# Will this change to a Trainium2 kernel pass its check?

The kernel runs 3 model parts in a row (switch, bloom560, glmedge) on the 8 cores of one Trainium2 chip. It is written with Tile and Bass and kept as a source tree under src/, which a build step joins into one file. The check builds it, runs it in the instruction-level simulator with the race detector on, and compares the outputs with a reference. The source before the change passes.

## The change

~~~diff
--- a/src/bloom/inputs.py
+++ b/src/bloom/inputs.py
@@ -1,13 +1,12 @@
 from src.bloom.config import D, KQ, MASKED, NEW, SPAN, TAIL
 from src.common.kinds import ALU, F32, P, bcast, rows
-from src.common.linear import accumulate
-from src.common.stream import Load, matrix, on_all_partitions
+from src.common.linear import accumulate, evacuate
+from src.common.stream import Load, matrix
 BL_LOADS = [
     Load("bl_wo", "experts", matrix("bloom560_w_o"), 4),
     Load("bl_up", "experts", matrix("bloom560_w_up"), 2),
-    Load("bl_bo", "bl.qkv", on_all_partitions("bloom560_b_o", D), 1),
-    Load("bl_bdown", "bl.qkv", on_all_partitions("bloom560_b_down", D), 1),
-    Load("bl_down", "bl.qkv", matrix("bloom560_w_down"), 4),
+    Load("bl_down", "bl.qkv", matrix("bloom560_w_down"), 4, (0, 12)),
+    Load("bl_down", "bl.proj", matrix("bloom560_w_down"), 4, (12, 16)),
 ]
 def clear_folded(env, b):
     for key, slot in (("tail", "bl_tail"), ("ga", "bl_ga"), ("ba", "bl_ba")):
@@ -27,6 +26,18 @@
         v = b[name]
         load(f"bloom560_{name[0]}_a", 1, v[:, 0, :], v[:, 1, :])
     env.w.group([tail] + [b[n] for n in ("wq", "wk", "wv", "ga", "ba")], dmas)
+def load_rows(env, b):
+    b["rows"] = env.sb("bl_rows")
+    env.w.group([b["rows"]], [(b["rows"][0:1, i, :], rows(env.ins[f"bloom560_b_{name}"], 0, [[D, 1], [1, D]]))
+                              for i, name in enumerate(("o", "down"))])
+def spread_rows(env, b):
+    for i, name in enumerate(("bo", "bdown")):
+        b[name] = env.sb("bl_" + name)
+        for n, on in ((0, "act"), (1, "dve")):
+            part = slice(n * 512, (n + 1) * 512)
+            ps = env.ps("low", [P, 512], F32)
+            accumulate(env, ps[:], [(env.consts.ones[0:1, :], b["rows"][0:1, i, part])])
+            evacuate(env, b[name][:, part], ps[:], on)
 def fold(env, b):
     nc = env.nc
     ps = env.ps("low", [P, 4], F32)
--- a/src/bloom/mlp.py
+++ b/src/bloom/mlp.py
@@ -26,15 +26,15 @@
         env.nc.scalar.copy(out=b["theirs"][theirs, part], in_=bank[theirs, 0:512])
         env.nc.vector.tensor_tensor(out=b["x2"][own, part], in0=bank[own, 0:512], in1=b["x2"][own, part], op=ALU.add)
     return use
-def swap(b, odd, ns):
+def swap(b, odd, n):
     own, theirs = (slice(0, HALF), slice(HALF, P))[::1 if odd else -1]
-    parts = [slice(n * 512, (n + 1) * 512) for n in ns]
-    b["link"].to_peer([(b["from"][own, part], b["theirs"][theirs, part]) for part in parts])
+    part = slice(n * 512, (n + 1) * 512)
+    return b["link"].to_peer(b["from"][own, part], b["theirs"][theirs, part])
 def finish(env, b, odd, n):
     own, part = slice(0, HALF) if odd else slice(HALF, P), slice(n * 512, (n + 1) * 512)
     return env.nc.vector.tensor_tensor(out=b["y1"][own, part], in0=b["x2"][own, part], in1=b["from"][own, part], op=ALU.add)
 def odd_tokens(env, b):
-    b["hid"], b["theirs"], b["turn"] = env.sb("bl_hid"), env.sb("bl_theirs"), 0
+    b["hid"], b["theirs"], b["y1"], b["turn"] = env.sb("bl_hid"), env.sb("bl_theirs"), env.sb("bl_y1"), 0
     env.w.open("bl.hot", env.arrived(b["pair"][:, 1]))
     tiles = iter(range(2 * KH))
     def folds(f, at):
@@ -51,23 +51,28 @@
         folds(f, {9: "dve", 11: "act", 13: "dve", 15: "act"})
     for n in range(2):
         use = sums(env, b, True, n)
-        for on in ("dve", "act", "dve") if n == 0 else ("act", "dve", "act"):
-            fold(env, next(tiles), on)
+        fold(env, next(tiles), "act" if n else "dve")
+        fold(env, next(tiles), "dve" if n else "act")
+        if n:
+            finish(env, b, True, 0)
+        fold(env, next(tiles), "act" if n else "dve")
         use()
+        if n == 0:
+            b["link"].run(swap(b, True, 0))
     assert not [*tiles]
-    swap(b, True, (0, 1))
-def even_tokens(env, b):
-    b["y1"] = env.sb("bl_y1")
+    b["link"].run(swap(b, True, 1), odd_half(env, b, 0))
+def odd_half(env, b, n):
+    part = slice(n * 512, (n + 1) * 512)
+    return b["link"].to_all(env.g["all"][:, part], b["y1"][0:HALF, part], [0, 1])
+def even_tokens(env, b, home):
     for f in range(AHEAD, KF):
         up(env, b, f, of_both(b, False), lambda h: h[:, 2:4, :][:, ::-1, :])
         if f == AHEAD:
-            for n in range(2):
-                finish(env, b, True, n)
+            finish(env, b, True, 1)
     env.nc.scalar.preload_act_table_set(EXP_LN)
-    mine = b["y1"][0:HALF, :]
-    b["odd_home"] = b["link"].from_ranks(env.g["all"][:], mine, [0, 1], b["every"][0:HALF, :, :])
+    b["link"].run(odd_half(env, b, 1), home("odd"))
     return sums(env, b, False, 0)
 def last_sums(env, b):
     sums(env, b, False, 1)()
-    swap(b, False, [1])
+    b["link"].run(swap(b, False, 1))
 
--- a/src/bloom/norm.py
+++ b/src/bloom/norm.py
@@ -35,7 +35,7 @@
 def residual(env, t, b):
     x = b["x"] = env.sb("bl_x")
     for to, n in ((0, 768), (768, 256)):
-        env.nc.gpsimd.tensor_tensor(out=x[:, to:to + n], in0=t["y0"][:, 0:n], in1=env.w["bl_bo"][:, 0, to:to + n], op=ALU.add)
+        env.nc.gpsimd.tensor_tensor(out=x[:, to:to + n], in0=t["y0"][:, 0:n], in1=b["bo"][:, to:to + n], op=ALU.add)
 def second_norm(env, row, x, out):
     gain, bias = env.vec["bloom560_g_m"], env.vec["bloom560_b_m"]
     row.close()
--- a/src/bloom/output.py
+++ b/src/bloom/output.py
@@ -1,18 +1,22 @@
 from src.bloom.mlp import HALF, finish
 from src.common.kinds import P
 from src.common.order import by_place
+def parts(env, b):
+    (odd, _), (even, _) = by_place(env.outs[1], "i r d")
+    return {"odd": (b["every"][0:HALF, :, :], b["y1"][0:HALF, :], odd)} | {
+        n: (b["every"][HALF:P, :, cols], b["y1"][HALF:P, cols], even[:, :, cols])
+        for n, cols in enumerate((slice(0, 512), slice(512, 1024)))}
+def home(env, b, part):
+    every, mine, _ = parts(env, b)[part]
+    return b["link"].home(part, every, mine)
 def early(env, b):
     finish(env, b, False, 0)
-    b["even_home"] = b["link"].home(b["every"][HALF:P, :, 0:512], b["y1"][HALF:P, 0:512])
+    b["link"].run(home(env, b, 0))
 def store_early(env, b):
-    (odd, _), (even, _) = by_place(env.outs[1], "i r d")
-    b["link"].store([(b["odd_home"], odd), (b["even_home"], even[:, :, 0:512])])
+    b["link"].store([(part, *parts(env, b)[part][::2]) for part in ("odd", 0)])
 def last(env, b, g):
     finish(env, b, False, 1)
-    (_, _), (even, _) = by_place(env.outs[1], "i r d")
-    rest = b["every"][HALF:P, :, 512:1024]
-    b["link"].last_home([
-        (g["y"][:, :, :], g["sum"][:], env.outs[2][:, :].rearrange("t (r n) -> t r n", r=8)),
-        (rest, b["y1"][HALF:P, 512:1024], even[:, :, 512:1024])])
+    b["link"].last_home([(g["y"][:, :, :], g["sum"][:], env.outs[2][:, :].rearrange("t (r n) -> t r n", r=8)),
+                         parts(env, b)[1]])
     b["link"].close()
 
--- a/src/bloom/plan.py
+++ b/src/bloom/plan.py
@@ -18,8 +18,9 @@
     Slot("bl_slope", (2,), "sw.qkv", "bl.attn", "f32"),
     Slot("bl_gap_raw", (SPAN,), "sw.qkv", "sw.attn", "i32"),
     Slot("bl_bias", (2, SPAN), "sw.qkv", "bl.attn", "f32"),
-    Slot("bl_bo", (1, D), "bl.qkv", "bl.proj"),
-    Slot("bl_bdown", (1, D), "bl.qkv", "bl.proj"),
+    Slot("bl_rows", (2, D), "sw.proj", "bl.norm", parts=1),
+    Slot("bl_bo", (D,), "bl.norm", "bl.proj"),
+    Slot("bl_bdown", (D,), "bl.norm", "bl.proj"),
     Slot("bl_x", (D,), "bl.qkv", "bl.proj", "f32"),
     Slot("bl_stats", (4, 6), "sw.combine", "bl.proj", "f32"),
     Slot("bl_agg", (2,), "sw.combine", "bl.proj", "f32"),
@@ -36,7 +37,7 @@
     Slot("bl_hid", (KF, 256), "bl.hot", "bl.last"),
     Slot("bl_theirs", (D,), "bl.hot", "gl.out"),
     Slot("bl_from", (D,), "bl.proj", "gl.out"),
-    Slot("bl_y1", (D,), "bl.cold", "gl.out"),
+    Slot("bl_y1", (D,), "bl.hot", "gl.out"),
     Slot("bl_y1_every", (8, D), "bl.proj", "gl.out"),
 ]
 
--- a/src/bloom/project.py
+++ b/src/bloom/project.py
@@ -7,7 +7,7 @@
     b["pair"], b["from"], b["every"] = env.sb("bl_pair"), env.sb("bl_from"), env.sb("bl_y1_every")
     env.nc.gpsimd.memset(b["every"][64:128, :, 512:1024], 0.0)
     b["link"] = Link(env, [b["pair"][:, 1].rearrange("p k t -> p (k t)"), b["from"][:], g["all"][:], g["parts"][:, :, :],
-                           b["every"][:, :, :], g["y"][:, :, :]], 11)
+                           b["every"][:, :, :], g["y"][:, :, :]], 12)
 def project_out(env, b):
     nc = env.nc
     x2, row = env.sb("bl_x2"), RowStats(env)
@@ -28,6 +28,6 @@
     keep_warm(env, 4, "wide")
     nc.scalar.preload_act_table(ACT.Gelu_apprx_tanh)
     mine, theirs = (b["pair"][:, who].rearrange("p k t -> p (k t)") for who in range(2))
-    b["link"].to_peer([(theirs, mine)])
-    nc.gpsimd.tensor_tensor(out=x2[:], in0=x2[:], in1=env.w["bl_bdown"][:, 0, :], op=ALU.add)
+    b["link"].run(b["link"].to_peer(theirs, mine))
+    nc.gpsimd.tensor_tensor(out=x2[:], in0=x2[:], in1=b["bdown"][:], op=ALU.add)
 
--- a/src/common/consts.py
+++ b/src/common/consts.py
@@ -14,8 +14,8 @@
         make_identity(nc, self.ident[:])
         self.warm = env.sb("c_warm")
         nc.vector.memset(self.warm[:], 0.0)
-        self.one = env.sb("c_one")
-        nc.vector.memset(self.one[:], 1.0)
+        self.ones = env.sb("c_ones")
+        nc.vector.memset(self.ones[:], 1.0)
     def select(self, name, cols, fill, keep, op, base, step, down):
         env, nc = self.env, self.env.nc
         tile = env.sb(name)
--- a/src/common/exchange.py
+++ b/src/common/exchange.py
@@ -19,39 +19,41 @@
     def __init__(self, env, buffers, count):
         self.env, self.guard = env, directed(env, buffers, count)
         self.cc = self.guard.__enter__()
-        self.sems = list(self.cc.sems)
+        self.sems, self.homes = list(self.cc.sems), {}
     def close(self):
         assert not self.sems
         self.guard.__exit__(None, None, None)
     def take(self, count=1):
         taken, self.sems = self.sems[:count], self.sems[count:]
+        assert len(taken) == count, "open the link with more semaphores"
         return taken
-    def to_peer(self, sends):
-        sems = self.take(len(sends))
+    def run(self, *steps):
         for arm in arms(self.env):
+            for send, _ in steps:
+                send(arm)
+        for _, behind in steps:
+            behind()
+    def to_peer(self, dst, src):
+        (sem,) = self.take()
+        def send(arm):
             peer, mask = peer_of(arm)
-            for sem, (dst, src) in zip(sems, sends):
-                self.cc.remote_dma(dst, src, remote_sem=sem, pid=peer.pnc, routing_id=peer.rid, dma_engine_mask=mask)
-        for sem, (dst, _) in zip(sems, sends):
-            self.cc.wait_inc(sem, 16, acquire=[dst])
-    def from_ranks(self, dst, src, senders, every):
-        recv, home = self.take(2)
+            self.cc.remote_dma(dst, src, remote_sem=sem, pid=peer.pnc, routing_id=peer.rid, dma_engine_mask=mask)
+        return send, lambda: self.cc.wait_inc(sem, 16, acquire=[dst])
+    def to_all(self, dst, src, senders):
+        (sem,) = self.take()
         rows = src.shape[0]
-        for arm in arms(self.env):
+        def send(arm):
             if rank_of(arm) in senders:
                 first = senders.index(rank_of(arm)) * rows
-                self.cc.remote_dma_fused(fan_out(arm, recv, dst[first:first + rows], src))
-            self.to_root(arm, home, every, src)
-        self.cc.wait_inc(recv, len(senders) * FAN_ENGINES, acquire=[dst])
-        return home, every
+                self.cc.remote_dma_fused(fan_out(arm, sem, dst[first:first + rows], src))
+        return send, lambda: self.cc.wait_inc(sem, len(senders) * FAN_ENGINES, acquire=[dst])
+    def home(self, key, every, mine):
+        (sem,) = self.take()
+        self.homes[key] = sem
+        return lambda arm: self.to_root(arm, sem, every, mine), lambda: None
     def all_to_all(self, dst, src, pattern):
         (sem,) = self.take()
         self.cc.wait_inc(sem, self.cc.remote_dma_broadcast_einops(dst, src, remote_sem=sem, rearrange=pattern), acquire=[dst])
-    def home(self, every, mine):
-        (sem,) = self.take()
-        for arm in arms(self.env):
-            self.to_root(arm, sem, every, mine)
-        return sem, every
     def to_root(self, arm, sem, every, mine):
         root, mask = reach(arm, 0)
         self.cc.remote_dma(every[:, rank_of(arm), :], mine, remote_sem=sem, pid=root.pnc, routing_id=root.rid,
@@ -59,8 +61,8 @@
     def store(self, stores):
         for arm in arms(self.env):
             if not rank_of(arm):
-                for (sem, every), out in stores:
-                    self.cc.wait_inc(sem, sum(engines_between(r, 0) for r in range(8)), acquire=[every])
+                for key, every, out in stores:
+                    self.cc.wait_inc(self.homes[key], sum(engines_between(r, 0) for r in range(8)), acquire=[every])
                     self.env.nc.gpsimd.dma_start(out=out, in_=every)
     def last_home(self, sends):
         sems = self.take(len(sends))
--- a/src/common/plan.py
+++ b/src/common/plan.py
@@ -5,7 +5,7 @@
     Slot("c_mirror", (128,), "sw.norm", "sw.attn"),
     Slot("c_natural", (128,), "sw.qkv", "bl.norm"),
     Slot("c_placed", (128,), "sw.qkv", "bl.attn"),
-    Slot("c_one", (1,), "sw.norm", "gl.out"),
+    Slot("c_ones", (128,), "sw.norm", "bl.norm"),
     Slot("c_note", (1,), "sw.norm", "gl.out", bufs=2),
     Slot("c_warm", (512,), "sw.norm", "gl.out"),
     Slot("c_before", (128,), "sw.norm", "sw.combine"),
--- a/src/common/stream.py
+++ b/src/common/stream.py
@@ -1,6 +1,6 @@
 from dataclasses import dataclass
 from typing import Callable
-from src.common.kinds import P, rows
+from src.common.kinds import P
 from src.common.order import after
 RING = 6
 @dataclass
@@ -16,8 +16,6 @@
         w = w[:, :] if tile is None else w[tile, :, :]
         return w.rearrange("(k p) c -> p k c", p=P)
     return source
-def on_all_partitions(name, width):
-    return lambda env: rows(env.ins[name], 0, [[0, P], [width, 1], [1, width]])
 class Stream:
     def __init__(self, env, loads):
         self.env, self.loads, self.tiles, self.turn = env, loads, {}, 0
--- a/src/glm/inputs.py
+++ b/src/glm/inputs.py
@@ -1,7 +1,9 @@
 from src.common.stream import Load, matrix
 GL_LOADS = [
     Load("gl_gate", "bl.qkv", matrix("glmedge_w_gate"), 4),
-    Load("gl_up", "bl.proj", matrix("glmedge_w_up"), 4),
-    Load("gl_down", "bl.hot", matrix("glmedge_w_down"), 2),
+    Load("gl_up", "bl.proj", matrix("glmedge_w_up"), 4, (0, 8)),
+    Load("gl_up", "bl.hot", matrix("glmedge_w_up"), 4, (8, 16)),
+    Load("gl_down", "bl.hot", matrix("glmedge_w_down"), 2, (0, 4)),
+    Load("gl_down", "gl.hidden", matrix("glmedge_w_down"), 2, (4, 6)),
 ]
 
--- a/src/glm/prep.py
+++ b/src/glm/prep.py
@@ -7,7 +7,9 @@
     g["ht"] = [env.sb(f"gl_ht{half}") for half in range(2)]
     for half, on in ((0, "dve"), (1, "act")):
         flipped = transpose_blocks(env, "low" if half else "mid", g["all"][:, half * 512:(half + 1) * 512], 4)
-        evacuate(env, g["ht"][half][:], flipped[:], on)
+        copied = evacuate(env, g["ht"][half][:], flipped[:], on)
+        if half == 0:
+            env.w.open("gl.hidden", copied)
 def scales(env, g):
     sums = env.sb("gl_sums")
     for half, on in ((0, "dve"), (1, "act")):
--- a/src/schedule.py
+++ b/src/schedule.py
@@ -74,6 +74,7 @@
     sw_combine.output(env, t, first, bl_norm.watch_first(env, t))
 def while_tokens_travel(env):
     sw_route.turn_pickers(env, env.t)
+    bl_inputs.load_rows(env, env.b)
     keep_warm(env, 10)
     bl_inputs.fold(env, env.b)
 def bloom(env):
@@ -81,7 +82,8 @@
     env.enter("bl.norm")
     bl_norm.first_norm(env, t, b)
     bl_qkv.share(env, b)
-    keep_warm(env, 22)
+    bl_inputs.spread_rows(env, b)
+    keep_warm(env, 18)
     env.enter("bl.qkv")
     rest_of_v = bl_qkv.project(env, b)
     bl_norm.residual(env, t, b)
@@ -97,13 +99,13 @@
     env.enter("bl.hot")
     bl_mlp.odd_tokens(env, b)
     env.enter("bl.cold")
-    b["use"] = bl_mlp.even_tokens(env, b)
+    b["use"] = bl_mlp.even_tokens(env, b, lambda part: bl_output.home(env, b, part))
 def glm(env):
     b, g = env.b, env.g
     env.enter("gl.hidden")
     gl_prep.turn(env, g)
     b["use"]()
-    bl_mlp.swap(b, False, [0])
+    b["link"].run(bl_mlp.swap(b, False, 0))
     gl_prep.scales(env, g)
     env.t["store_y0"]()
     bl_output.early(env, b)
~~~

## Review

No result precedes this one. The change moves tile lifetimes, sends and semaphores in src/common/exchange.py and the plans. Which files and functions exist in src/, and how long is each?

~~~text
$ wc -l src/*
    1 src/NAME
   32 src/bloom/attend.py
   11 src/bloom/config.py
   56 src/bloom/inputs.py
   72 src/bloom/mlp.py
   50 src/bloom/norm.py
   17 src/bloom/output.py
   41 src/bloom/plan.py
   32 src/bloom/project.py
   51 src/bloom/qkv.py
  206 src/build.py
   64 src/common/arena.py
  115 src/common/attention.py
   50 src/common/consts.py
   36 src/common/env.py
  101 src/common/exchange.py
   15 src/common/kinds.py
   32 src/common/linear.py
   17 src/common/norms.py
   10 src/common/order.py
   68 src/common/pipe.py
   30 src/common/plan.py
   18 src/common/routes.py
   43 src/common/stream.py
   12 src/common/transpose.py
   29 src/common/vectors.py
    9 src/glm/config.py
   17 src/glm/down.py
    9 src/glm/fold.py
   26 src/glm/hidden.py
    6 src/glm/inputs.py
   14 src/glm/output.py
   20 src/glm/plan.py
   17 src/glm/prep.py
   15 src/main.py
  119 src/schedule.py
   33 src/switch/attend.py
   18 src/switch/combine.py
   14 src/switch/config.py
   73 src/switch/experts.py
   45 src/switch/inputs.py
   55 src/switch/plan.py
   21 src/switch/project.py
   63 src/switch/qkv.py
   56 src/switch/route.py
 1839 total
~~~

The listing showed 1839 lines, with placement likely in src/common/arena.py. How does src/common/arena.py place slots, and does it reject overlapping ones?

~~~text
$ cat -n src/common/arena.py | sed -n '1,64p'
1	from dataclasses import dataclass
2	from math import prod
3	from concourse import mybir
4	from src.common.kinds import BF16, F32, P
5	SBUF_BYTES = 212_863 // 32 * 32
6	SIZE = {"bf16": 2, "f32": 4, "i32": 4}
7	BANKS = {"wide": (0, 2, 2), "mid": (4, 1, 2), "low": (6, 1, 2)}
8	BANK_BYTES = 2048
9	@dataclass
10	class Slot:
11	    name: str
12	    shape: tuple
13	    first: str
14	    last: str
15	    dtype: str = "bf16"
16	    bufs: int = 1
17	    parts: int = P
18	    @property
19	    def bytes(self):
20	        return -(-prod(self.shape) * SIZE[self.dtype] // 32) * 32
21	def place(slots, order):
22	    at = {stage: i for i, stage in enumerate(order)}
23	    spans = {s.name: (at[s.first], at[s.last]) for s in slots}
24	    assert len(spans) == len(slots), "two slots have one name"
25	    placed, offsets = [], {}
26	    for s in sorted(slots, key=lambda s: (spans[s.name][0] - spans[s.name][1], -s.bytes * s.bufs)):
27	        a, b = spans[s.name]
28	        taken = sorted((o, o + n) for o, n, c, d in placed if c <= b and a <= d)
29	        off = 0
30	        for lo, hi in taken:
31	            if off + s.bytes * s.bufs <= lo:
32	                break
33	            off = max(off, hi)
34	        assert off + s.bytes * s.bufs <= SBUF_BYTES, f"{s.name}: {off} + {s.bytes * s.bufs} bytes do not fit"
35	        placed.append((off, s.bytes * s.bufs, a, b))
36	        offsets[s.name] = off
37	    return offsets
38	class Arena:
39	    def __init__(self, env, slots, order):
40	        self.slots = {s.name: s for s in slots}
41	        self.offsets = place(slots, order)
42	        self.types = {"bf16": BF16, "f32": F32, "i32": mybir.dt.int32}
43	        self.pool = env.stack.enter_context(env.tc.tile_pool(name="arena", bufs=1))
44	        self.banks = env.stack.enter_context(env.tc.psum_pool(name="banks", bufs=1))
45	        self.order, self.now, self.count = list(order), 0, 0
46	    def enter(self, stage):
47	        self.now += 1
48	        assert self.order[self.now - 1] == stage, f"stage {stage} is out of order"
49	    def sbuf(self, name):
50	        s = self.slots[name]
51	        now = self.order[self.now - 1]
52	        live = self.order[self.order.index(s.first):self.order.index(s.last) + 1]
53	        assert now in live, f"{name} lives in {live}, not in {now}"
54	        self.count += 1
55	        return self.pool.tile(
56	            [s.parts, *s.shape], self.types[s.dtype], name=f"{name}_{self.count}", tag=name, bufs=s.bufs,
57	            offset=self.offsets[name])
58	    def psum(self, name, shape, dtype):
59	        first, banks, bufs = BANKS[name]
60	        self.count += 1
61	        assert prod(shape[1:]) * (4 if dtype == F32 else 2) <= banks * BANK_BYTES
62	        return self.banks.tile(
63	            shape, dtype, name=f"{name}_{self.count}", tag=name, bufs=bufs, offset=first * BANK_BYTES,
64	            padded_shape=[P, banks * BANK_BYTES // (4 if dtype == F32 else 2)] if len(shape) == 2 else None)
~~~

The listing gave src/common/stream.py 43 lines. How are loads split, keyed and ordered, and does Load accept a fifth argument as a range?

~~~text
$ cat -n src/common/stream.py | sed -n '1,43p'
1	from dataclasses import dataclass
2	from typing import Callable
3	from src.common.kinds import P, rows
4	from src.common.order import after
5	RING = 6
6	@dataclass
7	class Load:
8	    slot: str
9	    window: str
10	    source: Callable
11	    step: int
12	    part: tuple = (0, None)
13	def matrix(name, tile=None):
14	    def source(env):
15	        w = env.ins[name]
16	        w = w[:, :] if tile is None else w[tile, :, :]
17	        return w.rearrange("(k p) c -> p k c", p=P)
18	    return source
19	def on_all_partitions(name, width):
20	    return lambda env: rows(env.ins[name], 0, [[0, P], [width, 1], [1, width]])
21	class Stream:
22	    def __init__(self, env, loads):
23	        self.env, self.loads, self.tiles, self.turn = env, loads, {}, 0
24	        self.sems = [env.tc.alloc_semaphore(f"stream{i}") for i in range(RING)]
25	    def group(self, tiles, dmas, behind=None):
26	        sem = self.sems[self.turn % RING]
27	        self.turn += 1
28	        with self.env.tc.tile_critical(name="loads", done={(sem, 16 * len(dmas)): tiles}) as section:
29	            for dst, src in dmas:
30	                self.env.nc.sync.dma_start(out=dst, in_=src).then_inc(sem, 16)
31	        if behind is not None:
32	            after(self.env, section, behind)
33	    def open(self, window, behind=None):
34	        for load in self.loads:
35	            if load.window == window:
36	                src = load.source(self.env)
37	                if load.slot not in self.tiles:
38	                    self.tiles[load.slot] = self.env.sb(load.slot)
39	                dst, (first, last) = self.tiles[load.slot], load.part
40	                steps = [slice(k, k + load.step) for k in range(first, last or src.shape[1], load.step)]
41	                self.group([dst], [(dst[:, k, :], src[:, k, :]) for k in steps], behind)
42	    def __getitem__(self, slot):
43	        return self.tiles[slot]
~~~

The earlier lines showed stage spans deciding offsets and six rotating load semaphores. What slots do src/bloom/plan.py lines hold in each stage?

~~~text
$ cat -n src/bloom/plan.py | sed -n '1,41p'
1	from src.bloom.config import D, FH, KD, KF, KQ, SPAN
2	from src.common.arena import Slot
3	BL_SLOTS = [
4	    Slot("bl_wq", (KQ, 128), "sw.norm", "bl.qkv"),
5	    Slot("bl_wk", (KQ, 128), "sw.norm", "bl.qkv"),
6	    Slot("bl_wv", (KQ, 128), "sw.norm", "bl.attn"),
7	    Slot("bl_tail", (3, KQ, 128), "sw.norm", "sw.proj"),
8	    Slot("bl_ga", (2, KQ), "sw.norm", "sw.proj"),
9	    Slot("bl_ba", (2, KQ), "sw.norm", "sw.proj"),
10	    Slot("bl_wo", (8, D), "sw.proj", "bl.proj"),
11	    Slot("bl_up", (KD, FH), "sw.proj", "bl.cold"),
12	    Slot("bl_down", (KF, D), "bl.qkv", "bl.last"),
13	    Slot("bl_fold", (2, KQ, 128), "sw.proj", "sw.proj", "f32"),
14	    Slot("bl_bq", (1,), "sw.proj", "bl.attn", "f32"),
15	    Slot("bl_bk", (1,), "sw.proj", "bl.attn", "f32"),
16	    Slot("bl_bv", (1,), "sw.proj", "bl.attn", "f32"),
17	    Slot("bl_slope_raw", (2,), "sw.qkv", "bl.attn"),
18	    Slot("bl_slope", (2,), "sw.qkv", "bl.attn", "f32"),
19	    Slot("bl_gap_raw", (SPAN,), "sw.qkv", "sw.attn", "i32"),
20	    Slot("bl_bias", (2, SPAN), "sw.qkv", "bl.attn", "f32"),
21	    Slot("bl_bo", (1, D), "bl.qkv", "bl.proj"),
22	    Slot("bl_bdown", (1, D), "bl.qkv", "bl.proj"),
23	    Slot("bl_x", (D,), "bl.qkv", "bl.proj", "f32"),
24	    Slot("bl_stats", (4, 6), "sw.combine", "bl.proj", "f32"),
25	    Slot("bl_agg", (2,), "sw.combine", "bl.proj", "f32"),
26	    Slot("bl_rstd", (1,), "sw.combine", "bl.proj", "f32"),
27	    Slot("bl_xh", (D,), "bl.norm", "bl.proj"),
28	    Slot("bl_ht", (KQ, 128), "bl.norm", "bl.qkv"),
29	    *(Slot(f"bl_hall{part}", (8, k, 128), "sw.proj", "bl.attn") for part, k in enumerate((1, 2, 3))),
30	    *(Slot(f"bl_{name}{n}", (512,), "bl.qkv", "bl.attn") for name in "qk" for n in range(2)),
31	    *(Slot(f"bl_v{n}", (4, 128), "bl.qkv", "bl.attn") for n in range(2)),
32	    Slot("bl_mix_t", (8, 128), "bl.attn", "bl.proj"),
33	    Slot("bl_mix_in", (8, 128), "bl.attn", "bl.proj"),
34	    Slot("bl_x2", (D,), "bl.proj", "gl.out", "f32"),
35	    Slot("bl_pair", (2, KD, 128), "bl.proj", "bl.cold"),
36	    Slot("bl_hid", (KF, 256), "bl.hot", "bl.last"),
37	    Slot("bl_theirs", (D,), "bl.hot", "gl.out"),
38	    Slot("bl_from", (D,), "bl.proj", "gl.out"),
39	    Slot("bl_y1", (D,), "bl.cold", "gl.out"),
40	    Slot("bl_y1_every", (8, D), "bl.proj", "gl.out"),
41	]
~~~

Which lines in src name consts.one, ones, or the link of the exchange?

~~~text
$ grep -rnE '\.ones?\b|c_one|Load\("gl|link"\]\.|env\.b\["link|w\.open\("(gl|bl)|g\["all"\]|memset|bl_hall|\["every"\]' src
src/bloom/output.py:6:    b["even_home"] = b["link"].home(b["every"][HALF:P, :, 0:512], b["y1"][HALF:P, 0:512])
src/bloom/output.py:9:    b["link"].store([(b["odd_home"], odd), (b["even_home"], even[:, :, 0:512])])
src/bloom/output.py:13:    rest = b["every"][HALF:P, :, 512:1024]
src/bloom/output.py:14:    b["link"].last_home([
src/bloom/output.py:17:    b["link"].close()
src/bloom/inputs.py:15:        env.nc.gpsimd.memset(b[key][:], 0.0)
src/bloom/mlp.py:32:    b["link"].to_peer([(b["from"][own, part], b["theirs"][theirs, part]) for part in parts])
src/bloom/mlp.py:38:    env.w.open("bl.hot", env.arrived(b["pair"][:, 1]))
src/bloom/mlp.py:68:    b["odd_home"] = b["link"].from_ranks(env.g["all"][:], mine, [0, 1], b["every"][0:HALF, :, :])
src/bloom/project.py:7:    b["pair"], b["from"], b["every"] = env.sb("bl_pair"), env.sb("bl_from"), env.sb("bl_y1_every")
src/bloom/project.py:8:    env.nc.gpsimd.memset(b["every"][64:128, :, 512:1024], 0.0)
src/bloom/project.py:9:    b["link"] = Link(env, [b["pair"][:, 1].rearrange("p k t -> p (k t)"), b["from"][:], g["all"][:], g["parts"][:, :, :],
src/bloom/project.py:10:                           b["every"][:, :, :], g["y"][:, :, :]], 11)
src/bloom/project.py:18:            env.w.open("bl.proj", first)
src/bloom/project.py:31:    b["link"].to_peer([(theirs, mine)])
src/bloom/plan.py:29:    *(Slot(f"bl_hall{part}", (8, k, 128), "sw.proj", "bl.attn") for part, k in enumerate((1, 2, 3))),
src/bloom/qkv.py:7:    b["hall"] = [env.sb(f"bl_hall{part}") for part in range(len(PARTS))]
src/bloom/qkv.py:46:                env.w.open("bl.qkv", mm)
src/switch/attend.py:7:    env.nc.gpsimd.memset(t["mix_t"][64:128, :, :], 0.0)
src/common/consts.py:12:            nc.vector.memset(self.eps[eps], eps)
src/common/consts.py:16:        nc.vector.memset(self.warm[:], 0.0)
src/common/consts.py:17:        self.one = env.sb("c_one")
src/common/consts.py:18:        nc.vector.memset(self.one[:], 1.0)
src/common/consts.py:22:        nc.gpsimd.memset(tile[:], keep)
src/common/consts.py:29:        nc.gpsimd.memset(tile[:], 0.0)
src/common/consts.py:42:        nc.gpsimd.memset(block[:], 1.0)
src/common/plan.py:8:    Slot("c_one", (1,), "sw.norm", "gl.out"),
src/glm/output.py:6:    g["all"], g["parts"], g["y"] = (env.sb(f"gl_{n}") for n in ("all", "parts", "y"))
src/glm/output.py:7:    env.nc.gpsimd.memset(g["y"][:], 0.0)
src/glm/output.py:9:    b["link"].all_to_all(g["parts"][:], g["part"][:], "R p (S n) -> S p R n")
src/glm/output.py:14:    env.nc.vector.tensor_tensor(out=g["sum"][:], in0=ps[:], in1=g["all"][:, bass.ds((env.pid & 3) * OUT, OUT)], op=ALU.add)
src/glm/inputs.py:3:    Load("gl_gate", "bl.qkv", matrix("glmedge_w_gate"), 4),
src/glm/inputs.py:4:    Load("gl_up", "bl.proj", matrix("glmedge_w_up"), 4),
src/glm/inputs.py:5:    Load("gl_down", "bl.hot", matrix("glmedge_w_down"), 2),
src/glm/prep.py:9:        flipped = transpose_blocks(env, "low" if half else "mid", g["all"][:, half * 512:(half + 1) * 512], 4)
src/glm/prep.py:14:        sum_squares(env, sums[:, half:half + 1], g["all"][:, half * 512:(half + 1) * 512], env.sb("gl_sq")[:], on=on)
~~~

No reader of the old one-column constant appeared in the list. The Link in src/bloom/project.py takes 11 semaphores. How do src/bloom/mlp.py lines order folds, swaps, finish and the odd half?

~~~text
$ cat -n src/bloom/mlp.py | sed -n '1,72p'
1	from src.bloom.config import KD, KF
2	from src.common.consts import EXP_LN
3	from src.common.kinds import ACT, ALU, F32, P
4	from src.common.linear import accumulate
5	from src.glm.config import KH
6	from src.glm.fold import fold
7	AHEAD = 8
8	HALF = P // 2
9	def up(env, b, f, tokens, blocks):
10	    b["turn"] += 1
11	    bank = env.ps("low" if b["turn"] % 2 else "mid", [P, 2, HALF], F32)
12	    accumulate(env, bank[:], ((env.w["bl_up"][:, k, f * P:(f + 1) * P], tokens(k)) for k in range(KD)))
13	    env.nc.scalar.activation(out=blocks(b["hid"][:, f, :].rearrange("p (a t) -> p a t", t=HALF)), in_=bank[:],
14	                             func=ACT.Gelu_apprx_tanh, bias=env.vec["bloom560_b_up"][:, f:f + 1])
15	def of(b, who):
16	    return lambda k: b["pair"][:, who, k, :].rearrange("p (a t) -> p a t", t=HALF)
17	def of_both(b, odd):
18	    part = slice(0, HALF) if odd else slice(HALF, P)
19	    return lambda k: b["pair"][:, :, k, part]
20	def sums(env, b, odd, n):
21	    part, cols = slice(n * 512, (n + 1) * 512), slice(0, P) if odd else slice(P, 2 * P)
22	    bank = env.ps("wide", [P, 1024], F32)
23	    accumulate(env, bank[:, 0:512], ((b["hid"][:, f, cols], env.w["bl_down"][:, f, part]) for f in range(KF)))
24	    def use():
25	        own, theirs = (slice(0, HALF), slice(HALF, P))[::1 if odd else -1]
26	        env.nc.scalar.copy(out=b["theirs"][theirs, part], in_=bank[theirs, 0:512])
27	        env.nc.vector.tensor_tensor(out=b["x2"][own, part], in0=bank[own, 0:512], in1=b["x2"][own, part], op=ALU.add)
28	    return use
29	def swap(b, odd, ns):
30	    own, theirs = (slice(0, HALF), slice(HALF, P))[::1 if odd else -1]
31	    parts = [slice(n * 512, (n + 1) * 512) for n in ns]
32	    b["link"].to_peer([(b["from"][own, part], b["theirs"][theirs, part]) for part in parts])
33	def finish(env, b, odd, n):
34	    own, part = slice(0, HALF) if odd else slice(HALF, P), slice(n * 512, (n + 1) * 512)
35	    return env.nc.vector.tensor_tensor(out=b["y1"][own, part], in0=b["x2"][own, part], in1=b["from"][own, part], op=ALU.add)
36	def odd_tokens(env, b):
37	    b["hid"], b["theirs"], b["turn"] = env.sb("bl_hid"), env.sb("bl_theirs"), 0
38	    env.w.open("bl.hot", env.arrived(b["pair"][:, 1]))
39	    tiles = iter(range(2 * KH))
40	    def folds(f, at):
41	        if f in at:
42	            fold(env, next(tiles), at[f])
43	    for f in range(AHEAD):
44	        up(env, b, f, of(b, 0), lambda h: h[:, 0::3, :])
45	        folds(f, {0: "dve", 3: "dve", 6: "dve"})
46	    for f in range(AHEAD):
47	        up(env, b, f, of(b, 1), lambda h: h[:, 1:3, :])
48	        folds(f, {1: "act", 4: "dve", 6: "act"})
49	    for f in range(AHEAD, KF):
50	        up(env, b, f, of_both(b, True), lambda h: h[:, 0:2, :])
51	        folds(f, {9: "dve", 11: "act", 13: "dve", 15: "act"})
52	    for n in range(2):
53	        use = sums(env, b, True, n)
54	        for on in ("dve", "act", "dve") if n == 0 else ("act", "dve", "act"):
55	            fold(env, next(tiles), on)
56	        use()
57	    assert not [*tiles]
58	    swap(b, True, (0, 1))
59	def even_tokens(env, b):
60	    b["y1"] = env.sb("bl_y1")
61	    for f in range(AHEAD, KF):
62	        up(env, b, f, of_both(b, False), lambda h: h[:, 2:4, :][:, ::-1, :])
63	        if f == AHEAD:
64	            for n in range(2):
65	                finish(env, b, True, n)
66	    env.nc.scalar.preload_act_table_set(EXP_LN)
67	    mine = b["y1"][0:HALF, :]
68	    b["odd_home"] = b["link"].from_ranks(env.g["all"][:], mine, [0, 1], b["every"][0:HALF, :, :])
69	    return sums(env, b, False, 0)
70	def last_sums(env, b):
71	    sums(env, b, False, 1)()
72	    swap(b, False, [1])
~~~

Which stage spans and sizes do the shared slots of src/common/plan.py have, for the placement of the new tiles?

~~~text
$ cat -n src/common/plan.py | sed -n '1,30p'
1	from src.common.arena import Slot
2	from src.common.vectors import LATE, count
3	COMMON_SLOTS = [
4	    Slot("c_ident", (128,), "sw.norm", "gl.out"),
5	    Slot("c_mirror", (128,), "sw.norm", "sw.attn"),
6	    Slot("c_natural", (128,), "sw.qkv", "bl.norm"),
7	    Slot("c_placed", (128,), "sw.qkv", "bl.attn"),
8	    Slot("c_one", (1,), "sw.norm", "gl.out"),
9	    Slot("c_note", (1,), "sw.norm", "gl.out", bufs=2),
10	    Slot("c_warm", (512,), "sw.norm", "gl.out"),
11	    Slot("c_before", (128,), "sw.norm", "sw.combine"),
12	    Slot("c_block", (128,), "sw.norm", "sw.combine"),
13	    Slot("c_raw", (128,), "sw.norm", "sw.attn", "i32"),
14	    Slot("c_count", (128,), "sw.norm", "sw.combine", "f32"),
15	    Slot("c_eps0", (1,), "sw.norm", "gl.hidden", "f32"),
16	    Slot("c_eps1", (1,), "sw.norm", "bl.proj", "f32"),
17	    Slot("v_late_rows", (128,), "sw.norm", "sw.proj"),
18	    Slot("v_late", (count(LATE),), "sw.proj", "bl.cold", "f32"),
19	]
20	def attention_slots(layer):
21	    stage = f"{layer}.attn"
22	    return [
23	        Slot(f"{layer}_at_s", (1024,), stage, stage, "f32", bufs=3),
24	        Slot(f"{layer}_at_p", (1024,), stage, stage, bufs=3),
25	        Slot(f"{layer}_at_pt", (8, 128), stage, stage, bufs=3),
26	        Slot(f"{layer}_at_top", (1,), stage, stage, "f32", bufs=4),
27	        Slot(f"{layer}_at_sum", (2,), stage, stage, "f32", bufs=4),
28	        Slot(f"{layer}_at_inv", (2,), stage, stage, "f32", bufs=4),
29	        Slot(f"{layer}_at_mix", (128,), stage, stage, bufs=2),
30	    ]
~~~

Which stage spans and sizes do the slots of src/switch/plan.py have?

~~~text
$ cat -n src/switch/plan.py | sed -n '1,55p'
1	from src.common.arena import Slot
2	from src.switch.config import BIAS_A, BIAS_B, D, EXPERTS, F, KD, KF, SLOTS, STACK
3	SLOT_COLS = EXPERTS * SLOTS
4	SW_SLOTS = [
5	    Slot("sw_x", (8, D), "sw.norm", "sw.norm"),
6	    Slot("sw_sq", (D,), "sw.norm", "sw.norm", bufs=2),
7	    Slot("sw_ss", (2,), "sw.norm", "sw.norm", "f32", bufs=4),
8	    Slot("sw_xs", (D,), "sw.norm", "sw.norm", bufs=3),
9	    Slot("sw_ht", (KD, 1024), "sw.norm", "sw.attn"),
10	    Slot("sw_raw_w", (KD, 192), "sw.norm", "sw.qkv", bufs=3),
11	    Slot("sw_ga", (KD,), "sw.norm", "sw.norm"),
12	    Slot("sw_wq", (KD, 128), "sw.norm", "sw.qkv"),
13	    Slot("sw_wk", (KD, 128), "sw.norm", "sw.qkv"),
14	    Slot("sw_wv", (KD, 128), "sw.norm", "sw.attn"),
15	    Slot("sw_bias_a", (BIAS_A,), "sw.norm", "sw.attn"),
16	    Slot("sw_bias_b", (BIAS_B,), "sw.norm", "sw.attn"),
17	    Slot("sw_q", (1024,), "sw.qkv", "sw.attn"),
18	    Slot("sw_qb", (512,), "sw.qkv", "sw.attn"),
19	    *(Slot(f"sw_k{n}", (512,), "sw.qkv", "sw.attn") for n in range(2)),
20	    Slot("sw_v", (8, 128), "sw.attn", "sw.attn"),
21	    Slot("sw_mix_t", (8, 128), "sw.norm", "sw.proj"),
22	    Slot("sw_mix_in", (8, 128), "sw.norm", "sw.proj"),
23	    Slot("sw_wo", (8, D), "sw.norm", "sw.proj"),
24	    Slot("sw_own", (D,), "sw.norm", "sw.proj"),
25	    Slot("sw_gm", (D,), "sw.norm", "sw.proj"),
26	    Slot("sw_x2", (D,), "sw.proj", "sw.combine", "f32"),
27	    Slot("sw_sq2", (D // 2,), "sw.proj", "sw.proj", bufs=2),
28	    Slot("sw_sums", (2,), "sw.proj", "sw.proj", "f32"),
29	    Slot("sw_ss2", (1,), "sw.proj", "sw.proj", "f32"),
30	    Slot("sw_h2", (D,), "sw.proj", "sw.combine"),
31	    Slot("sw_gates", (8, EXPERTS), "sw.norm", "sw.combine"),
32	    Slot("sw_gown", (EXPERTS,), "sw.norm", "sw.combine"),
33	    Slot("sw_each", (EXPERTS,), "sw.proj", "sw.combine"),
34	    Slot("sw_by_core", (16,), "sw.proj", "sw.combine"),
35	    Slot("sw_mask", (8, EXPERTS), "sw.proj", "sw.combine"),
36	    Slot("sw_mown", (EXPERTS,), "sw.proj", "sw.combine"),
37	    Slot("sw_most", (2,), "sw.proj", "sw.combine", "f32"),
38	    Slot("sw_rounds", (1,), "sw.proj", "sw.combine", "i32"),
39	    Slot("sw_pos", (EXPERTS,), "sw.proj", "sw.combine", "f32"),
40	    Slot("sw_pick", (SLOT_COLS,), "sw.proj", "sw.combine"),
41	    Slot("sw_gpick", (STACK, 128), "sw.proj", "sw.combine"),
42	    Slot("sw_gpick_t", (STACK, 128), "sw.proj", "sw.combine"),
43	    Slot("sw_gpick_t_more", (STACK, 128), "sw.combine", "sw.combine"),
44	    Slot("sw_out", (8, KD * SLOTS), "sw.proj", "sw.combine"),
45	    Slot("sw_in", (8, KD * SLOTS), "sw.proj", "sw.combine"),
46	    Slot("sw_gate", (KD, F), "sw.norm", "sw.combine"),
47	    Slot("sw_up", (KD, F), "sw.norm", "sw.combine"),
48	    Slot("sw_down", (KF, D), "sw.norm", "sw.combine"),
49	    Slot("sw_hid", (KF, SLOT_COLS), "sw.proj", "sw.combine"),
50	    Slot("sw_act", (SLOT_COLS,), "sw.proj", "sw.combine", "f32", bufs=4),
51	    *(Slot(f"sw_back{j}", (D,), "sw.proj", "sw.combine") for j in range(STACK)),
52	    *(Slot(f"sw_home{j}", (D,), "sw.proj", "sw.combine") for j in range(STACK)),
53	    *(Slot(f"sw_home_more{j}", (D,), "sw.combine", "sw.combine") for j in range(STACK)),
54	    Slot("sw_y0", (D,), "sw.combine", "gl.hidden"),
55	]
~~~

Which stage spans and sizes do the slots of src/glm/plan.py have, gl_all and gl_down among them?

~~~text
$ cat -n src/glm/plan.py | sed -n '1,20p'
1	from src.common.arena import Slot
2	from src.glm.config import D, FC, HALF_D, KD, KF, OUT
3	GL_SLOTS = [
4	    Slot("gl_gate", (KD, FC), "bl.qkv", "gl.hidden"),
5	    Slot("gl_up", (KD, FC), "bl.proj", "gl.hidden"),
6	    Slot("gl_down", (KF, D), "bl.hot", "gl.down"),
7	    Slot("gl_fold", (FC,), "bl.hot", "bl.cold", bufs=4),
8	    Slot("gl_all", (HALF_D,), "bl.proj", "gl.out"),
9	    Slot("gl_scale", (1,), "gl.hidden", "gl.hidden", "f32"),
10	    Slot("gl_sums", (2,), "gl.hidden", "gl.hidden", "f32"),
11	    Slot("gl_sq", (HALF_D // 2,), "gl.hidden", "gl.hidden", bufs=2),
12	    *(Slot(f"gl_ht{half}", (4, 128), "gl.hidden", "gl.hidden") for half in range(2)),
13	    Slot("gl_act", (FC // 2,), "gl.hidden", "gl.hidden", "f32", bufs=2),
14	    Slot("gl_hid", (FC,), "gl.hidden", "gl.down"),
15	    *(Slot(f"gl_hid_t{n}", (KF // 2, 128), "gl.down", "gl.down") for n in range(2)),
16	    Slot("gl_part", (D,), "gl.down", "gl.out"),
17	    Slot("gl_parts", (8, OUT), "bl.proj", "gl.out"),
18	    Slot("gl_sum", (OUT,), "gl.out", "gl.out"),
19	    Slot("gl_y", (8, OUT), "bl.proj", "gl.out"),
20	]
~~~

The change has bl_rows joining sw.proj to bl.norm and bl_y1 joining bl.hot, so memory is hazard one; load order, Link counts and early arrivals in gl_all are others. Do the glm constants KD and KF match the new load ranges 0 to 16 and 0 to 6?

~~~text
$ cat -n src/glm/config.py | sed -n '1,9p'
1	D = 2048
2	HALF_D = 1024
3	KD = D // 128
4	KH = KD // 2
5	F = 6144
6	FC = F // 8
7	KF = FC // 128
8	OUT = D // 8
9	EPS = 1e-6
~~~

KD is 16 and KF 6 for glm, so the ranges (0,8),(8,16),(0,4),(4,6) cover their tiles. What do the docs state on sems per collective, done counts, semaphore reuse and early arrivals?

~~~text
$ grep -rnE 'done=|sems=|alternate_barrier|wait_inc|semaphores (left|are|per)|tile_critical.*done' docs
(library or docs, not printed)
~~~

The docs pointed to lines 135 to 160 and 329 of docs/trainium-docs/programming-models/02-tile.md; done values count from the section entry, and line 329 asks that the tracing of a wait_inc follow the sends by this core that belong to the counted set, and precede the next collective that shares both replica_groups and stream with it, or that gets the same semaphore. What else bounds a shared done semaphore there?

~~~text
$ cat -n docs/trainium-docs/programming-models/02-tile.md | sed -n '145,166p'
(library or docs, not printed)
~~~

The last lines showed that done counts start at section entry and that an increment by a section of this core on a semaphore listed in done is held back until the count of the section before it is complete, which closes reuse of the six load semaphores. Open stay the size of v_late, the internals of fused sends and src/common/routes.py. Does the changed kernel pass the check?

## Verdict

1. Alters: biases load as one row and are spread by ones matmuls, weight loads are split, odd sums are swapped and sent per half.
2. Memory: arena.py places by stage span. By hand, gl_down (24576 bytes, bl.hot to gl.down) likely ends near 205752, under 212832 at line 5; bl_rows, bl_bo and bl_bdown find gaps. The size of v_late was not read. Likely closed.
3. Loads: gl KD 16 and KF 6 match the ranges. Both groups list the whole tile in done, and gl_up (8,16) is traced in bl.hot before the folds. Shared semaphores are counted from section entry (02-tile.md 147, 157). Closed.
4. Semaphores: pair 1, odd swaps 2, odd halves 2, odd home 1, even swaps 2, even home 1, all_to_all 1, last_home 2 make 12, equal to the Link count. Closed.
5. Swap: finish for half 0 reads bl_from after the traced wait_inc; later copies write bl_theirs on other columns or partitions, so no sent source is overwritten. gl_all and bl_from are Link buffers from bl.proj. Closed.
6. Deadlock: each core sends half 0 before its wait, and the peer's send needs no half 1. The gl.hidden load waits for a DVE copy that precedes it. Likely closed.
7. Weighing most: memory fit; it likely holds. Fused sends with 512 columns stay unread and open.

Forecast: passes.

## The check

~~~text
tile_stack_switch_bloom560_glmedge.py: 43 modules, 1704 lines
Relative error of output 0 in the simulator: 3.939e-03
Relative error of output 1 in the simulator: 6.662e-03
Relative error of output 2 in the simulator: 7.619e-03
1 passed
~~~

## What the pass rests on

The run passed with relative errors 3.939e-03, 6.662e-03 and 7.619e-03, so the answer to the earlier question is yes. The new early finish of odd half 0 reads bl_from behind the wait_inc of its swap. Does the kernel fail when that read is traced before the swap of half 0?

The wait_inc traced by the swap of odd half 0 acquires the rows of bl_from that the peer writes, so finish for half 0 on the vector engine, traced later in src/bloom/mlp.py, waits for the arrival. With finish traced before the swap it has no such wait, while the peer sends this half only after its own sums of it are copied to bl_theirs. It then reads bytes of bl_from that no send has filled, and the check should report a bad read or a race against the remote write.

~~~diff
--- a/src/bloom/mlp.py
+++ b/src/bloom/mlp.py
@@ -53,11 +53,10 @@
         use = sums(env, b, True, n)
         fold(env, next(tiles), "act" if n else "dve")
         fold(env, next(tiles), "dve" if n else "act")
-        if n:
-            finish(env, b, True, 0)
         fold(env, next(tiles), "act" if n else "dve")
         use()
         if n == 0:
+            finish(env, b, True, 0)
             b["link"].run(swap(b, True, 0))
     assert not [*tiles]
     b["link"].run(swap(b, True, 1), odd_half(env, b, 0))
~~~

The build succeeds and the simulator stops at the vector add of finish for odd half 0 with an uninitialized read of bl_from, likely on the first core to reach it; a RaceCondition is less likely.

~~~text
tile_stack_switch_bloom560_glmedge.py: 43 modules, 1703 lines
E   concourse.bass_interp.WorkerFailure: Worker process crashed during simulation: 1 (exit code 1), 2 (exit code 1), 3 (exit code 1), 4 (exit code 1), 5 (exit code 1), 6 (exit code 1), 7 (exit code 1), 8 (exit code 1)
E   Worker 1 raised RuntimeError: Attempt to read data for sbuf tensor bl_from_490_3189 (id: 335) accessed memory that's potentially conflicting with
E     - bl_at_s_452_3067 (debug: Some(OpDebugInfo(OpDebugInfoData { op_name: None, tensorizer_id: None, filename: Some("tile_stack_switch_bloom560_glmedge.py"), lineno: Some(86), bass_funcname: Some("common_arena__Arena.sbuf"), kernel_name: Some("test_tile_stack_switch_bloom560_glmedge:timed_kernel"), 
E    [len(self.mem_ids) = 376]
E   caused by RuntimeError: in instruction I-3718: OpDebugInfo(OpDebugInfoData { op_name: None, tensorizer_id: None, filename: Some("tile_stack_switch_bloom560_glmedge.py"), lineno: Some(861), bass_funcname: Some("bloom_mlp__finish"), kernel_name: Some("test_tile_stack_switch_bloom560_glmedge:timed_kernel"), 
E   (The other workers' errors are in this exception's `raised`, and on stderr.)
1 failed
~~~

## Why

In src/bloom/mlp.py the changed kernel traces finish for odd half 0 after the swap of that half, whose wait_inc in src/common/exchange.py acquires the part of bl_from that the peer fills. That version passed. The try moved only this finish ahead of that swap, and all eight workers crashed. Worker 1's error stands in finish: its read of bl_from was potentially conflicting with bl_at_s, a tile of bl.attn, so it found bytes last written through another tile. The runs do not isolate the load splits, the spread biases, the twelve semaphores or the placement. In these versions, finish of an odd half traced after the swap whose wait_inc acquires its part of bl_from held, and finish of odd half 0 traced before that swap failed.

Read before the verdict: src/common/arena.py:1-64, src/common/stream.py:1-43, src/bloom/plan.py:1-41, src/bloom/mlp.py:1-72, src/common/plan.py:1-30, src/switch/plan.py:1-55, src/glm/plan.py:1-20, src/glm/config.py:1-9, docs/trainium-docs/programming-models/02-tile.md:145-166.
